# Will this change to a Trainium2 kernel pass its check?

The kernel runs 3 model parts in a row (falcon, hunyuan, whisper) on the 8 cores of one Trainium2 chip. It is written with Tile and Bass and kept as a source tree under src/, which a build step joins into one file. The check builds it, runs it in the instruction-level simulator with the race detector on, and compares the outputs with a reference. The source before the change passes.

## The change

~~~diff
--- a/src/hunyuan/ahead.py
+++ b/src/hunyuan/ahead.py
@@ -91,7 +91,7 @@
         k.stream.section("text", [plan_text(k)])
     last, ops = f.stored[2][1], {}
     for name, size, emit, free in (
-        ("small", 0.6, small, [f.down_pe[3, 2]]), ("text", 1.2, text, []), ("w_o", 4.0, w_o, []),
+        ("small", 0.6, small, [f.down_pe[3, 2]]), ("text", 2.6, text, []), ("w_o", 4.0, w_o, []),
         ("own_rows", 0.3, lambda: load_own_rows(k, k.nc.sync), [settled]),
         ("w_cq", 4.0, w_cq, [*turned, f.down_pe[3, 0]]),
     ):
--- a/src/hunyuan/plan.py
+++ b/src/hunyuan/plan.py
@@ -95,24 +95,22 @@
     turn_mix2(k, 0, 5)
     cross_values(k, 2, pt[2])
     pt.append(cross_turn(k, 3, p[3]))
+    part345 = k.keep("part345", [128, 33])
+    mod_matvec(k, wm345, k.cols, part345[:])
+    k.exchange.broadcast(k.m345[:], part345[:], repeat="R p t -> S p R t")
     accs = [k.bank("coacc", [128, 4, OWN], F32) for _ in range(3)]
     co_part(k, accs, 0, 5)
     cross_values(k, 3, pt[3])
     turn_mix2(k, 5, 8)
-    part345 = k.keep("part345", [128, 33])
-    mod_matvec(k, wm345, k.cols, part345[:])
-    k.exchange.broadcast(k.m345[:], part345[:], repeat="R p t -> S p R t")
     co_part(k, accs, 5, 8)
     turn_mix2(k, 8, KT)
     warm_pe(k, 1, 4)
+    mod_finish(k, k.m345[:, :, 0:2 * KT], k.modT[:, KT:3 * KT], k.vecT[:, KT:3 * KT])
+    prepare_up(k, 0, 3)
     co_part(k, accs, 8, KT)
-    mod_finish(k, k.m345[:, :, 2 * KT:3 * KT], k.modT[:, 3 * KT:4 * KT], k.vecT[:, 3 * KT:4 * KT])
-    split_gate(k)
 def ffn_up(k, load_next):
     nc = k.nc
     centre(k)
-    for g in (0, 4, 8):
-        gate_rows(k, g)
     for k0, k1 in ((0, 3), (3, KT)):
         k.exchange.broadcast(k.cAll[0][:, :, k0:k1, :], k.cT[:, 0, k0:k1, :], repeat="R p m t -> S p R m t")
     deviation(k)
@@ -122,8 +120,11 @@
     k.stream.after_arrival("w_down", k.wdn.loads(), k.rall[:])
     nc.scalar.preload_act_table(ACTF.Gelu_apprx_tanh)
     alloc_ffn(k)
-    mod_finish(k, k.m345[:, :, 0:2 * KT], k.modT[:, KT:3 * KT], k.vecT[:, KT:3 * KT])
-    prepare_up(k, 0, KT)
+    prepare_up(k, 3, KT)
+    mod_finish(k, k.m345[:, :, 2 * KT:3 * KT], k.modT[:, 3 * KT:4 * KT], k.vecT[:, 3 * KT:4 * KT])
+    split_gate(k)
+    for g in (0, 4, 8):
+        gate_rows(k, g)
     own_gate(k)
     load_next()
     up_first(k, {4: lambda: residual_rows(k)})
--- a/src/whisper/loads.py
+++ b/src/whisper/loads.py
@@ -27,6 +27,7 @@
     k.stream.section("whisper", [vectors(k), w_qkv, mem(0) + k.w_ck.loads(), mem(1, 2)])
 def load_rest(k):
     k.stream.section("whisper_rest", k.rest)
+    k.first += [tile[:] for tile in (k.w_oO, *k.mem[1:])]
 def vectors(k):
     rows = [
         ("rowsA", D, ("g_a", "b_a")), ("rowsB", D, ("g_c", "b_c", "g_m", "b_m")),
~~~

## Review

The diff moves mod_finish, prepare_up, split_gate and gate_rows across the end of the cross part and ffn_up in src/hunyuan/plan.py. This read asks what stands around both hunks: which calls precede the moved ones, and where the tile part345 is made.

~~~text
$ cat -n src/hunyuan/plan.py | sed -n '60,139p'
60	def to_x2(k):
61	    nc = k.nc
62	    k.rstd = k.keep("rstd", [128, OWN])
63	    k.qc = k.at("qc", [E, H, OWN], BF)
64	    k.cT = k.at("cT", [128, 2, KT, HALF], BF)
65	    k.x2rows = k.at("x2rows", [OWN, D], BF)
66	    k.rall = k.at("rall", [128, 8, OWN], F32)
67	    k.x2tok = k.at("x2tok", [128, NT, SL], BF)
68	    k.cAll = [k.at("cAll", [128, 8, KT, HALF], BF, plus=8448 * hf) for hf in range(2)]
69	    k.exchange.open(Block([k.m345, *k.cAll, k.rall, k.x2tok], 6))
70	    k.x2T = k.xpT
71	    alloc_cross(k)
72	    q2 = [cq_group(k, 0)]
73	    b0 = k.vcol["b_co"]
74	    nc.vector.tensor_tensor(k.x1T[:], k.x1T[:], spread(k.vecT[:, b0:b0 + KT], OWN), ALU.add)
75	    q2.append(cq_group(k, 1))
76	    cq_norm(k, 0, q2[0])
77	    q2.append(cq_group(k, 2))
78	    cq_norm(k, 1, q2[1])
79	    p, pt = [cross_scores(k, 0)], []
80	    q2.append(cq_group(k, 3))
81	    cq_norm(k, 2, q2[2])
82	    p.append(cross_scores(k, 1))
83	    pt.append(cross_turn(k, 0, p[0]))
84	    wm345, plan_m345 = plan_wmod(k, "wmod345", 33 * 128, 33 * 128)
85	    k.wup = Weight(k, "w_up", rows_apart(k.ins["w_up"]), KT, HID, 3)
86	    k.stream.after_arrival("wm345", [*plan_m345, *k.wup.loads()], k.Vall[:])
87	    p.append(cross_scores(k, 2))
88	    cross_values(k, 0, pt[0])
89	    cq_norm(k, 3, q2[3])
90	    pt.append(cross_turn(k, 1, p[1]))
91	    p.append(cross_scores(k, 3))
92	    cross_values(k, 1, pt[1])
93	    pt.append(cross_turn(k, 2, p[2]))
94	    warm_pe(k, 2, 2)
95	    turn_mix2(k, 0, 5)
96	    cross_values(k, 2, pt[2])
97	    pt.append(cross_turn(k, 3, p[3]))
98	    accs = [k.bank("coacc", [128, 4, OWN], F32) for _ in range(3)]
99	    co_part(k, accs, 0, 5)
100	    cross_values(k, 3, pt[3])
101	    turn_mix2(k, 5, 8)
102	    part345 = k.keep("part345", [128, 33])
103	    mod_matvec(k, wm345, k.cols, part345[:])
104	    k.exchange.broadcast(k.m345[:], part345[:], repeat="R p t -> S p R t")
105	    co_part(k, accs, 5, 8)
106	    turn_mix2(k, 8, KT)
107	    warm_pe(k, 1, 4)
108	    co_part(k, accs, 8, KT)
109	    mod_finish(k, k.m345[:, :, 2 * KT:3 * KT], k.modT[:, 3 * KT:4 * KT], k.vecT[:, 3 * KT:4 * KT])
110	    split_gate(k)
111	def ffn_up(k, load_next):
112	    nc = k.nc
113	    centre(k)
114	    for g in (0, 4, 8):
115	        gate_rows(k, g)
116	    for k0, k1 in ((0, 3), (3, KT)):
117	        k.exchange.broadcast(k.cAll[0][:, :, k0:k1, :], k.cT[:, 0, k0:k1, :], repeat="R p m t -> S p R m t")
118	    deviation(k)
119	    k.exchange.broadcast(k.rall[:], k.rstd[:], repeat="R p t -> S p R t")
120	    k.exchange.broadcast(k.cAll[1][:], k.cT[:, 1, :, :], repeat="R p m t -> S p R m t")
121	    k.wdn = Weight(k, "w_down", rows_apart(k.ins["w_down"]), HT, D, 2)
122	    k.stream.after_arrival("w_down", k.wdn.loads(), k.rall[:])
123	    nc.scalar.preload_act_table(ACTF.Gelu_apprx_tanh)
124	    alloc_ffn(k)
125	    mod_finish(k, k.m345[:, :, 0:2 * KT], k.modT[:, KT:3 * KT], k.vecT[:, KT:3 * KT])
126	    prepare_up(k, 0, KT)
127	    own_gate(k)
128	    load_next()
129	    up_first(k, {4: lambda: residual_rows(k)})
130	    for ht in range(HT):
131	        up_second(k, ht)
132	def down_tiles(k):
133	    k.recv = [k.at("recv", [128, 8, SL], BF, plus=2816 * i) for i in range(NT)]
134	    k.outg = [Rows(k.at("outg", [128, 8, SL], BF, plus=2816 * i)) for i in range(NT)]
135	    return [*k.recv, *k.outg]
~~~

Both hunks were shown: prepare_up(k, 0, 3) now runs before alloc_ffn, which stands at src/hunyuan/plan.py:124, and the matvec moves ahead of co_part. This grep, from those names in the diff, asks where prepare_up, mod_finish, mod_matvec, split_gate, gate_rows, own_gate, alloc_ffn and the helpers bank, keep and at are defined, among others.

~~~text
$ grep -rnE 'def (prepare_up|mod_finish|mod_matvec|split_gate|gate_rows|own_gate|alloc_ffn|alloc_cross|co_part|turn_mix2|plan_wmod|centre|deviation|cross_values|warm_pe|up_first|bank|keep|at|load_rest)\b' src
src/hunyuan/cross.py:43:def alloc_cross(k):
src/hunyuan/cross.py:110:def cross_values(k, g, pt):
src/hunyuan/cross.py:118:def turn_mix2(k, m0, m1):
src/hunyuan/cross.py:125:def co_part(k, accs, k0, k1):
src/hunyuan/norm2.py:9:def centre(k):
src/hunyuan/norm2.py:18:def deviation(k):
src/hunyuan/norm2.py:24:def split_gate(k):
src/hunyuan/norm2.py:30:def gate_rows(k, g):
src/hunyuan/norm2.py:38:def own_gate(k):
src/hunyuan/mod.py:28:def plan_wmod(k, key, c0, n, pieces=1):
src/hunyuan/mod.py:51:def mod_matvec(k, pieces, cols, part):
src/hunyuan/mod.py:54:def mod_finish(k, every, dst, bias):
src/hunyuan/ffn.py:7:def alloc_ffn(k):
src/hunyuan/ffn.py:13:def prepare_up(k, k0, k1):
src/hunyuan/ffn.py:36:def up_first(k, meanwhile):
src/hunyuan/context.py:13:def warm_pe(k, n, b):
src/whisper/loads.py:28:def load_rest(k):
src/common/arena.py:15:    def bank(self, name, shape, dtype, bank):
src/common/arena.py:50:    def at(self, key, shape, dtype, name=None, plus=0):
src/common/arena.py:52:    def keep(self, name, shape, dtype, frame=None):
src/common/arena.py:62:    def bank(self, key, shape, dtype, at=None, name=None):
src/common/context.py:30:    def keep(self, name, shape, dtype=F32, frame=None):
~~~

The diff also touches m345, modT, vecT and, in src/whisper/loads.py, the list k.first. This grep, from names in the diff and in the listing of plan.py, asks which lines of src name m345, k.first, wup, k.cols, w_oO, k.mem and k.rest.

~~~text
$ grep -rnE 'm345|k\.first\b|\.wup\b|w_oO|k\.rest\b|k\.mem\b|wm345|wmod345|k\.cols\b' src
src/hunyuan/plan.py:31:    k.m2, k.m345 = (k.keep(f"mall{n}", [128, 8, n]) for n in (11, 33))
src/hunyuan/plan.py:33:    k.cols = [block(j) for j in range(33)]
src/hunyuan/plan.py:36:        mod_matvec(k, k.wm2, k.cols[0:KT], part2[:])
src/hunyuan/plan.py:69:    k.exchange.open(Block([k.m345, *k.cAll, k.rall, k.x2tok], 6))
src/hunyuan/plan.py:84:    wm345, plan_m345 = plan_wmod(k, "wmod345", 33 * 128, 33 * 128)
src/hunyuan/plan.py:85:    k.wup = Weight(k, "w_up", rows_apart(k.ins["w_up"]), KT, HID, 3)
src/hunyuan/plan.py:86:    k.stream.after_arrival("wm345", [*plan_m345, *k.wup.loads()], k.Vall[:])
src/hunyuan/plan.py:103:    mod_matvec(k, wm345, k.cols, part345[:])
src/hunyuan/plan.py:104:    k.exchange.broadcast(k.m345[:], part345[:], repeat="R p t -> S p R t")
src/hunyuan/plan.py:109:    mod_finish(k, k.m345[:, :, 2 * KT:3 * KT], k.modT[:, 3 * KT:4 * KT], k.vecT[:, 3 * KT:4 * KT])
src/hunyuan/plan.py:125:    mod_finish(k, k.m345[:, :, 0:2 * KT], k.modT[:, KT:3 * KT], k.vecT[:, KT:3 * KT])
src/hunyuan/ffn.py:21:        w, s, last = k.wup.row(kt), k.s3[:, kt, :], kt == KT - 1
src/hunyuan/ffn.py:23:        nc.vector.tensor_scalar(k.wup.row(kt), k.wup.row(kt), k.modT[:, 2 * KT + kt:2 * KT + kt + 1], None, ALU.mult)
src/hunyuan/ffn.py:28:    k.wup.stationary(k.nc, up[:], lambda kt: k.cAll[hf][:, :, kt, :], block(ht), kts)
src/whisper/mlp.py:107:    for ap in k.first:
src/whisper/project.py:27:    tiles = [(k.w_oO[:, r, :], k.MO[:, r, :]) for r in range(NC)]
src/whisper/plan.py:41:    k.first += [t[:] for t in shared if t is not k.OUT]
src/whisper/loads.py:12:    k.mem = [k.ahead(f"mem{f}", [128, D], BF) for f in range(NF)]
src/whisper/loads.py:14:    k.w_oO = k.ahead("w_oO", [128, NC, CW], BF)
src/whisper/loads.py:21:        return [Load(k.mem[f], [(k.mem[f][:], memr[:, f])]) for f in fs]
src/whisper/loads.py:22:    w_o = [Load(k.w_oO, [(k.w_oO[:, 0::2], wo[0:128]), (k.w_oO[:, 1::2], wo[192:320])])]
src/whisper/loads.py:25:    k.rest = [mem(3, 4), w_o + mem(5), k.w_cq.loads() + k.w_cv.loads()]
src/whisper/loads.py:26:    k.first += [load.tile[:] for load in [*w_qkv, *k.w_ck.loads(), *k.w_cq.loads(), *k.w_cv.loads()]]
src/whisper/loads.py:29:    k.stream.section("whisper_rest", k.rest)
src/whisper/background.py:20:            k.last = turn(nc, [(pt[:, a, :], k.mem[f][:, 5 * half + a :: NK]) for a in range(5)], k.ident)
src/common/layout.py:36:    wmod345=R0, p=R4, cpt=R4 + 4096, mix2=R4 + 7168, mix2T=R4 + 9984, q2=R4 + 12096, x2b=R4 + 13632, csq=R4 + 15744,
~~~

The greps pointed to ffn.py:7-28 for alloc_ffn and prepare_up, which scales wup in place by modT and may start its sums there. This read asks which bank and tiles prepare_up writes, and which tiles alloc_ffn creates.

~~~text
$ cat -n src/hunyuan/ffn.py | sed -n '1,60p'
1	from src.common.base import ALU, AXX, BF, ENG, F32, block
2	from src.common.evacuate import ACT, copy, gelu, hi_lo
3	from src.common.ordering import scoped
4	from src.common.tensor import accumulate
5	from src.common.topology import arms
6	from src.hunyuan.config import D, HALF, HT, KT, NT, SL
7	def alloc_ffn(k):
8	    k.hid = k.at("hid", [128, HT, NT, 128], BF)
9	    k.u3 = k.ring("u3", [128, 8, HALF], F32, 3)
10	    k.t4 = k.ring("t4", [128, 4, SL], F32, 2)
11	    k.o = k.ring("o", [128, SL], BF, NT)
12	@scoped
13	def prepare_up(k, k0, k1):
14	    nc = k.nc
15	    if k0 == 0:
16	        s3 = k.s3 = k.keep("s3", [128, KT, 2], BF)
17	        hi_lo(nc, s3[:, :, 0], s3[:, :, 1], k.modT[:, KT:2 * KT])
18	        k.bps = k.bank("bps", [128, HT, 2], F32)
19	        k.bup = k.keep("bup", [128, HT])
20	    for kt in range(k0, k1):
21	        w, s, last = k.wup.row(kt), k.s3[:, kt, :], kt == KT - 1
22	        accumulate(nc, [(k.bps[:, ht, :], w[:, block(ht)], s, ht == 0 and kt == 0, last) for ht in range(HT)])
23	        nc.vector.tensor_scalar(k.wup.row(kt), k.wup.row(kt), k.modT[:, 2 * KT + kt:2 * KT + kt + 1], None, ALU.mult)
24	    if k1 == KT:
25	        nc.vector.tensor_reduce(k.bup[:], k.bps[:], AXX, ALU.add)
26	        nc.vector.tensor_tensor(k.bup[:], k.bup[:], k.vecT[:, k.vcol["b_up"]:k.vcol["b_up"] + HT], ALU.add)
27	def up_matmul(k, up, hf, ht, kts=None):
28	    k.wup.stationary(k.nc, up[:], lambda kt: k.cAll[hf][:, :, kt, :], block(ht), kts)
29	def up_finish(k, up, hf, ht):
30	    nc = k.nc
31	    u = k.u3.next()
32	    nc.vector.tensor_tensor(u[:], up[:], k.rall[:, :, HALF * hf:HALF * hf + HALF], ALU.mult)
33	    dst = k.hid[:, ht, 3 * hf:3 * hf + 3, :].rearrange("p i (r j) -> p r i j", r=8)
34	    gelu(nc, dst, u[:].rearrange("p r (i j) -> p r i j", j=16), k.bup[:, ht:ht + 1])
35	@scoped
36	def up_first(k, meanwhile):
37	    ups = [k.bank("up", [128, 8, HALF], F32) for ht in range(HT)]
38	    for kt in range(KT):
39	        for ht in range(HT):
40	            up_matmul(k, ups[ht], 0, ht, [kt])
41	        if kt in meanwhile:
42	            meanwhile[kt]()
43	    for ht in range(HT):
44	        up_finish(k, ups[ht], 0, ht)
45	@scoped
46	def up_second(k, ht):
47	    up = k.bank("up", [128, 8, HALF], F32)
48	    up_matmul(k, up, 1, ht)
49	    up_finish(k, up, 1, ht)
50	class Down:
51	    def __init__(self, k):
52	        self.k, self.parts = k, {}
53	        self.units = {f"D{tt}{c}": (lambda tt=tt, c=c: self.chunk(tt, c)) for tt in range(NT) for c in range(3)}
54	    def chunk(self, tt, c):
55	        k, nc = self.k, self.k.nc
56	        if c == 0:
57	            at = ("part", 2816 * tt) if tt < 3 else ("recv", 2816 * (tt - 3))
58	            self.parts[tt] = k.at(at[0], [128, D], BF, "part", plus=at[1])
59	        part, cols = self.parts[tt], slice(512 * c, min(512 * c + 512, D))
60	        d = k.bank("dn", [128, 512], F32)[:, 0:cols.stop - cols.start]
~~~

The key wmod345=R0 was shown at src/common/layout.py:36, so addresses are set in that file. This read asks where the keys qc, cT and w_up and the banks of coacc, up and prepare_up are placed.

~~~text
$ cat -n src/common/layout.py | sed -n '1,75p'
1	KB = 1024
2	END = 207 * KB + 512
3	SHARED = (209920, END)
4	FALCON = dict(
5	    w_up0=0, w_up1=16 * KB,
6	    x_late=0,
7	    h_in=16 * KB,
8	    w_o=32 * KB,
9	    mix_in=48 * KB,
10	    outbuf=32 * KB,
11	    own=76 * KB,
12	    h2=64 * KB,
13	    x2=80 * KB,
14	    mix_src=88 * KB,
15	    x=92 * KB, xn=100 * KB, h=108 * KB, w_qkv=124 * KB, v=148 * KB, ka=153 * KB, qa=161 * KB, pt=169 * KB,
16	    mix=181 * KB, junk=182 * KB,
17	    w_up2=92 * KB, w_up3=108 * KB, w_down1=124 * KB, w_down2=140 * KB, recv=156 * KB, part=168 * KB,
18	    rest=181 * KB,
19	)
20	FALCON_KEPT = [(189 * KB, SHARED[0])]
21	FALCON_BANKS = dict(acc=(0, 1), s0=(2,), s1=(3,), st=(4,), pv=(6, 7))
22	R4 = 0
23	R0 = R4 + 24640
24	R5 = R0 + 32768
25	E1 = R5 + 13824
26	R2 = E1 + 21440
27	R1 = R2 + 34144
28	R3 = R1 + 30976
29	E2 = R3 + 16896
30	E3 = E2 + 23904
31	HUNYUAN = dict(
32	    wmod01=R2, bm01r=R2 + 11264, wqkv=R2 + 16896, bqkvr=R2 + 28512, cond=R2 + 29568, hrows=R2 + 29920,
33	    bqkv=R2 - 1056, sq=R2 - 1568, ss=R2 - 1184, hT=R2, zn=R2 + 30048, wmod2=R3, z=R3 + 5632,
34	    w_o=R1, w_cq=R0, w_co=R2, qT=R4, kT=R4 + 3072, V=R4 + 6144, pt=R4 + 8288, mix=R4 + 22112,
35	    memx=R0 + 8128, wckv=R5 + 8192,
36	    wmod345=R0, p=R4, cpt=R4 + 4096, mix2=R4 + 7168, mix2T=R4 + 9984, q2=R4 + 12096, x2b=R4 + 13632, csq=R4 + 15744,
37	    qc=R5, cT=R5 + 3072, x2rows=R5 + 5184, rall=R5 + 8000, x2tok=R5 + 11072, cAll=R3,
38	    w_up=R1, part=R1 + 16896, w_down=R0, gate=R0 + 16896, hid=R0 + 22528,
39	    t4=R4, o=R4 + 5632, xb=R4 + 7168, u3=R4 + 17856, recv=R2, outg=R2 + 16896,
40	)
41	EARLY = [(E1, R2 - 1568), (E2, E3)]
42	HUNYUAN_KEPT = [(E3, SHARED[0])]
43	HUNYUAN_BANKS = dict(
44	    condT=(5,), modps=(6, 7, 3), b01ps=(5,), bqkvps=(6,), turnh=(4,), turnv=(0,),
45	    tp=(4, 5, 6, 7),
46	    se=(0, 1, 2, 0, 1, 5), s=(0, 1), st=(2, 4), row=(7,), pv=(6,),
47	    xot=(1, 2), mxt=(3,), acc=(0, 1, 2),
48	    cacc=(0, 1), cs=(3, 4, 7, 3, 0, 1, 4, 7), css=(2,), ctp=(5,), cpv=(6,), m2t=(2,), coacc=(0, 1, 7),
49	    mean=(3,), var=(4,), gps=(5, 6, 5), bps=(7,), xps=(6, 7),
50	    up=(0, 1, 2, 3, 4, 5), dn=(0, 1, 2, 3, 4, 0, 1, 2, 3, 4, 0, 1, 2, 3, 4, 0, 1, 0),
51	)
52	WHISPER = dict(memT=R1, w_up=R0, w_down=R2, w_coO=R0 + 22528, w_coC=R0 + 25088)
53	WHISPER_EARLY = [(E1, R2), (E2, E3), (R4 + 9280, R4 + 17856)]
54	WHISPER_BESIDE = [(R3, E2), (R1 + 15360, R1 + 16896), (R5, R5 + 11072), (R4 + 17856, R0), (R0 + 31744, R5),
55	                  (R1 + 25344, R3), (R0 + 16896, R0 + 22528)]
56	WHISPER_BEHIND = [(R1 + 16896, R1 + 25344), (R0 + 26368, R0 + 31744), (R0 + 12800, R0 + 16896), (R4, R4 + 9280),
57	                  (R2 + 12800, R2 + 16896), (R2 + 19712, R1)]
58	WHISPER_KEPT = WHISPER_BESIDE + WHISPER_BEHIND
59	WHISPER_BANKS = dict(
60	    lnA=(5,), hT=(7, 5), b_qkv=(2,), xres=(3,), qk=(6,), v=(7,),
61	    qkT=(5,), qkcT=(7,), s=(6, 5, 7), sPT=(6,), smix=(5,),
62	    memT=(0, 1), kv=(2, 3, 4), kv_late=(6, 7),
63	    x=(5, 6), gram=(7,),
64	    cqrows=(0,), cqgb=(5,), cq=(7,), cqT=(7,), cqcT=(5,),
65	    cs=(0, 3), PT=(0, 3, 1, 4), norm=(0,), co=(2,), coc=(5,),
66	    upgb=(4,), x2t=(7,), up=(0, 1, 2, 3, 4), dn=(7, 5, 0), ln3=(6,), red=(4,),
67	)
68	def _apart(what, spans):
69	    spans = sorted(spans)
70	    for (_, end), (start, _) in zip(spans, spans[1:]):
71	        assert end <= start, (what, end, start)
72	def _of(places, **sizes):
73	    return [(places[key], places[key] + size) for key, size in sizes.items()]
74	def check():
75	    for kept in (FALCON_KEPT, HUNYUAN_KEPT + EARLY, WHISPER_KEPT + WHISPER_EARLY):
~~~

The grep placed co_part at src/hunyuan/cross.py:125, cross_values at 110 and turn_mix2 at 118. This read asks which engines and banks they take, and what co_part leaves behind it when its last k-range ends.

~~~text
$ cat -n src/hunyuan/cross.py | sed -n '90,150p'
90	        for j in range(2):
91	            h = 4 * g + i + j
92	            nc.tensor.matmul(s[:, j, :], k.qc[0:E, h, :], k.Kall[0:E, h // 2, h % 2, :], start=True, stop=True)
93	        row_max(nc, neg[:, i:i + 2], s[:], negate=True)
94	        sc.append(s)
95	    nc.vector.tensor_tensor(neg[:], neg[:], k.rq[:, 4 * g:4 * g + 4], ALU.mult)
96	    p = k.p.next()
97	    for i in range(4):
98	        h = 4 * g + i
99	        exp_rows(nc, p[:, i, :], sc[i // 2][:, i % 2, :], neg[:, i:i + 1], k.rq[:, h:h + 1])
100	    return p
101	@scoped
102	def cross_turn(k, g, p):
103	    nc = k.nc
104	    tp = k.bank("ctp", [128, 8, OWN], BF)
105	    turn(nc, [(tp[:, 2 * i + j, :], p[:, i, block(j)]) for i in range(4) for j in range(2)], k.ident)
106	    pt = k.cpt.next()
107	    copy(nc, DVE, pt[:], tp[:])
108	    return pt
109	@scoped
110	def cross_values(k, g, pt):
111	    nc = k.nc
112	    pv = k.bank("cpv", [OWN, 4, E + 1], F32)
113	    for i in range(4):
114	        h = 4 * g + i
115	        chain(nc, pv[:, i, :], [(pt[:, 2 * i + j, :], k.Vall[:, h // 2, j, h % 2, :]) for j in range(2)])
116	    divide_by_sums(nc, k.mix2[:, 4 * g:4 * g + 4, :], pv, k.crec.next()[:])
117	@scoped
118	def turn_mix2(k, m0, m1):
119	    nc = k.nc
120	    m2 = k.mix2[:].rearrange("p h e -> p (h e)")
121	    tp = k.bank("m2t", [128, 8, OWN], BF)
122	    turn(nc, [(tp[:, m - m0, :], m2[:, block(m)]) for m in range(m0, m1)], k.ident)
123	    copy(nc, DVE, k.mix2T[:, m0:m1, :], tp[:, 0:m1 - m0, :])
124	@scoped
125	def co_part(k, accs, k0, k1):
126	    for g in range(0, KT, 4):
127	        n = min(4, KT - g)
128	        slots = []
129	        for mm in range(n):
130	            for kt in range(k0, k1):
131	                w, opens = k.wco.row(kt)[:, block(g + mm)], mm == 0 and kt == 0
132	                slots.append((accs[g // 4][:, mm, :], w, k.mix2T[:, kt, :], opens, kt == KT - 1))
133	        accumulate(k.nc, slots)
134	        if k1 == KT:
135	            co_finish(k, accs[g // 4], g, n)
136	def co_finish(k, acc, g, n):
137	    nc = k.nc
138	    nc.vector.tensor_tensor(k.x2T[:, g:g + n, :], acc[:, 0:n, :], k.x1T[:, g:g + n, :], ALU.add)
139	    copy(nc, ACT, k.x2b[:, g:g + n, :], k.x2T[:, g:g + n, :])
~~~

The reads showed coacc on banks 0, 1, 7 and bps on bank 7 (src/common/layout.py:48-49), so prepare_up now opens bps while accs[2] still sums. Other hazards are the earlier modps, gate rows meeting hid or up, and wup scaled earlier. The first grep named src/common/arena.py: how does bank release a shared bank?

~~~text
$ cat -n src/common/arena.py | sed -n '1,80p'
1	from src.common.base import bytes_of
2	from src.common.layout import END
3	BANK = 2048
4	class Arena:
5	    def __init__(self, tc, stack):
6	        self.sbuf = stack.enter_context(tc.sbuf_pool(name="arena", bufs=1))
7	        self.psum = stack.enter_context(tc.psum_pool(name="banks", bufs=1))
8	        self.serial = 0
9	    def _name(self, name):
10	        self.serial += 1
11	        return f"{name}_{self.serial}"
12	    def tile(self, name, shape, dtype, offset):
13	        assert offset + bytes_of(shape, dtype) <= END, (name, shape, offset)
14	        return self.sbuf.tile(list(shape), dtype, name=self._name(name), offset=offset)
15	    def bank(self, name, shape, dtype, bank):
16	        return self.psum.tile(list(shape), dtype, name=self._name(name), offset=BANK * bank)
17	class Frame:
18	    def __init__(self, arena, spans):
19	        self.arena, self.spans = arena, [list(span) for span in spans]
20	    def take(self, size):
21	        for span in self.spans:
22	            if span[0] + size <= span[1]:
23	                span[0] += size
24	                return span[0] - size
25	        raise MemoryError(f"{size} bytes, left: {self.spans}")
26	    def tile(self, name, shape, dtype):
27	        return self.arena.tile(name, shape, dtype, self.take(bytes_of(shape, dtype)))
28	class Ring:
29	    def __init__(self, arena, name, shape, dtype, offset=0, n=1, banks=None):
30	        self.arena, self.name, self.shape, self.dtype = arena, name, shape, dtype
31	        self.offset, self.banks, self.turn = offset, banks, 0
32	        self.n = n if banks is None else len(banks)
33	    def next(self):
34	        k, self.turn = self.turn % self.n, self.turn + 1
35	        if self.banks is not None:
36	            return self.arena.bank(self.name, self.shape, self.dtype, self.banks[k])
37	        return self.arena.tile(self.name, self.shape, self.dtype, self.offset + k * bytes_of(self.shape, self.dtype))
38	class Turns:
39	    def __init__(self, tiles):
40	        self.tiles, self.turn = tiles, 0
41	    def next(self):
42	        self.turn += 1
43	        return self.tiles[(self.turn - 1) % len(self.tiles)]
44	class Memory:
45	    def __init__(self, arena, places, kept, banks, **frames):
46	        self.arena, self.places, self.banks = arena, places, banks
47	        self.kept = Frame(arena, kept)
48	        self.frames = {name: Frame(arena, spans) for name, spans in frames.items()}
49	        self.taken = dict.fromkeys(banks, 0)
50	    def at(self, key, shape, dtype, name=None, plus=0):
51	        return self.arena.tile(name or key, shape, dtype, self.places[key] + plus)
52	    def keep(self, name, shape, dtype, frame=None):
53	        return self.frame(frame).tile(name, shape, dtype)
54	    def frame(self, name):
55	        return self.kept if name is None else self.frames[name]
56	    def ring(self, key, shape, dtype, n=1, frame=None):
57	        if key in self.banks:
58	            return Ring(self.arena, key, shape, dtype, banks=self.banks[key])
59	        if key in self.places:
60	            return Ring(self.arena, key, shape, dtype, self.places[key], n)
61	        return Ring(self.arena, key, shape, dtype, self.frame(frame).take(n * bytes_of(shape, dtype)), n)
62	    def bank(self, key, shape, dtype, at=None, name=None):
63	        if at is None:
64	            banks = self.banks[key]
65	            at = banks[self.taken[key] % len(banks)]
66	            self.taken[key] += 1
67	        return self.arena.bank(name or key, shape, dtype, at)
~~~

The bank clash at src/common/layout.py:48-49 depends on the release rule and on whether a function marked scoped keeps order. This grep, from the import of scoped at src/hunyuan/ffn.py:3, asks where that decorator and accumulate are defined and whether src names a release.

~~~text
$ grep -rnE 'def (scoped|accumulate|chain|hi_lo)\b|release|tile_pool|\.tile\(|priority' src
src/whisper/plan.py:51:    down.tile(0)
src/whisper/plan.py:52:    down.tile(1)
src/whisper/plan.py:58:    down.tile(2)
src/whisper/plan.py:61:    down.tile(3)
src/common/evacuate.py:21:def hi_lo(nc, hi, lo, x):
src/common/arena.py:14:        return self.sbuf.tile(list(shape), dtype, name=self._name(name), offset=offset)
src/common/arena.py:16:        return self.psum.tile(list(shape), dtype, name=self._name(name), offset=BANK * bank)
src/common/arena.py:27:        return self.arena.tile(name, shape, dtype, self.take(bytes_of(shape, dtype)))
src/common/arena.py:37:        return self.arena.tile(self.name, self.shape, self.dtype, self.offset + k * bytes_of(self.shape, self.dtype))
src/common/arena.py:51:        return self.arena.tile(name or key, shape, dtype, self.places[key] + plus)
src/common/arena.py:53:        return self.frame(frame).tile(name, shape, dtype)
src/common/tensor.py:1:def chain(nc, out, pairs, first=True, last=True):
src/common/tensor.py:5:def accumulate(nc, slots):
src/common/constants.py:7:        self.ident = self.frame.tile("ident", [P, P], BF)
src/common/constants.py:16:            self.tiles[name] = self.frame.tile(name, shape, dtype)
src/common/planner.py:42:    def accumulate(self, tag, steps, prio, after=None, scope=None):
src/common/ordering.py:14:def scoped(stage):
~~~

Arena.bank places each tile at a fixed offset in one pool (src/common/arena.py:15-16, 62-67), with no release of its own. This grep, from the offset argument there, asks where docs state what a tile overlapping an older, still used tile waits for.

~~~text
$ grep -rnE 'overlap|offset=|released|last (use|access|reader)|deadlock' docs
(library or docs, not printed)
~~~

The scoped decorator was shown at src/common/ordering.py:14, and prepare_up and co_part carry it. This read asks whether it ties the order of instructions or the lifetime of tiles such as bps and coacc.

~~~text
$ cat -n src/common/ordering.py | sed -n '1,50p'
1	from concourse import mybir
2	def wait_for(tc, inst, after, reason):
3	    info = mybir.DependencyInfo(mybir.DependencyClass.Sync, mybir.DependencyReason.DATA)
4	    tc.add_manual_dep(inst.ins, after.ins.name, info, reason=reason)
5	def no_order(tc, inst, earlier, reason):
6	    tc.declare_no_dep(inst.ins, earlier if isinstance(earlier, str) else earlier.ins, reason=reason)
7	def hold(engine, ap):
8	    return engine.keepalive_nop([engine.lower_ap(ap)])
9	def under(nc, tag, emit):
10	    def run():
11	        with nc.named_scope(tag):
12	            return emit()
13	    return run
14	def scoped(stage):
15	    def run(k, *args, **kw):
16	        tag = stage.__name__ + "_".join(str(a) for a in args if isinstance(a, (int, str)))
17	        with k.nc.named_scope(tag):
18	            return stage(k, *args, **kw)
19	    return run
~~~

The decorator at src/common/ordering.py:14-19 wraps the call in nc.named_scope; no wait is written there. The docs grep pointed to docs/trainium-docs/programming-models/02-tile.md:48-65 for tiles placed by offset. This read asks whether using an older tile after a new one has overwritten its bytes is refused, made to wait, or goes unreported.

~~~text
$ cat -n docs/trainium-docs/programming-models/02-tile.md | sed -n '28,75p'
(library or docs, not printed)
~~~

Line 48 of 02-tile.md says that a tile placed by offset is not written for the first time until the final use of the tiles written before it on the same bytes. Line 62 names one refused case, a single instruction with its input in one tile and its output in another over the same bytes. This grep, from tc at src/common/arena.py:5, asks whether src lets the scheduler reorder the tensor engine past prepare_up.

~~~text
$ grep -rnE 'manual_schedule|TileContext|[sS]chedul|in_order|tc\.[a-z_]+\(|reuse_waits|no_order\(' src
src/main.py:5:from src.schedule import run
src/hunyuan/attention.py:4:from src.common.planner import in_order
src/hunyuan/attention.py:75:    in_order("E00 R1 M200 E01 M210 M201 E02 M211 M202 E10 M212 V00 R2 M300 E11 V01 M310 M301 E12 M311 V02", jobs)
src/hunyuan/attention.py:76:    in_order("M302 E20 M312 V10 R3 E21 V11 E22 V12 X0 E30 V20 E31 V21 E32 L V22 V30 V31 V32 X1", jobs)
src/whisper/mlp.py:112:    no_order(k.tc, own, k.mark["cleared"], "ordered through rstd")
src/common/evacuate.py:29:            self.sems[engine] = self.tc.alloc_semaphore("drain_" + engine)
src/common/evacuate.py:37:        with self.tc.tile_critical(name=name, done=done):
src/common/arena.py:6:        self.sbuf = stack.enter_context(tc.sbuf_pool(name="arena", bufs=1))
src/common/arena.py:7:        self.psum = stack.enter_context(tc.psum_pool(name="banks", bufs=1))
src/common/stream.py:13:        self.ring = [tc.alloc_semaphore(f"stream{i}") for i in range(RING)]
src/common/stream.py:23:        with nc.named_scope("load_" + name), self.tc.tile_critical(name="load_" + name, done=done):
src/common/exchange.py:35:        opened = self.tc.collective(replica_groups=CHIP, sems=block.slots, shared_outs=[t[:] for t in block.tiles])
src/common/context.py:16:        stack.enter_context(tc.manual_schedule())
src/common/planner.py:114:def in_order(words, jobs):
src/common/ordering.py:4:    tc.add_manual_dep(inst.ins, after.ins.name, info, reason=reason)
src/common/ordering.py:5:def no_order(tc, inst, earlier, reason):
src/common/ordering.py:6:    tc.declare_no_dep(inst.ins, earlier if isinstance(earlier, str) else earlier.ins, reason=reason)
src/falcon/attention.py:43:                        no_order(k.tc, one, writer, "junk is never read")
~~~

The grep showed tc.manual_schedule at src/common/context.py:16, so instructions likely stay in emission order; its text was not read. The cycle then stands: bps waits for the last use of accs[2] on bank 7, which is emitted after it. The moved matvec, the gate rows and the k.first addition stay open. What does the check report?

## Verdict

1. The change puts prepare_up(k, 0, 3) before co_part(k, accs, 8, KT). It also moves the matvec, the gate steps and adds whisper tiles to k.first.
2. Banks: coacc=(0, 1, 7) and bps=(7,) at src/common/layout.py:48-49. Three coacc tiles are made at plan.py:98, and Memory.bank deals them in order (arena.py:62-67), so accs[2] is bank 7. co_part uses accs[g // 4] for g in steps of four.
3. Before: co_part(8, KT), whose co_finish reads each acc (cross.py:134-138), was emitted at plan.py:108, ahead of prepare_up at 126. bps waited only for earlier instructions.
4. Now: prepare_up with k0 == 0 makes bps and writes it with accumulate (ffn.py:18-22) while accs[2] holds partial sums. Tile holds back the first write of a tile placed by offset until the final use of the tiles written before it on the same bytes (02-tile.md:48). That last use, the add of co_finish, needs the sums of co_part(8, KT), which are emitted after the bps sums on the same engine, likely the tensor engine.
5. src/common/context.py:16 enters tc.manual_schedule, so the scheduler likely may not move co_part forward. scoped wraps the call in nc.named_scope and writes no wait (ordering.py:14-19). The bps sums wait for co_finish, and co_finish waits behind them: a cycle.
6. Open: the modps bank of the earlier matvec, gate rows after alloc_ffn, and k.first. The cycle outweighs them, since the build likely stops on it.

Forecast: deadlock.

## The check

~~~text
tile_stack_falcon_hunyuan_whisper.py: 51 modules, 3524 lines
E   concourse.bass_interp.DeadlockException: Deadlock detected!
E   Tile bps_626_12747 (needed by I-12749, InstMatmult from src/common/tensor.py:7) is waiting for a slot of tag 'offset=14336 bytes=2048 bufs=1 align_bytes=32' of pool 'banks' (bufs=1); all of that tag's slots are held by coacc_619_12623.
E   If the tiles on a line above must be live at the same time, raise bufs= for their tag or give some of them another tag.
E   If tiles on the same bytes must be live at the same time, give one of them other bytes, for example with offset= or a larger ring window.
Core 0 deadlocked waiting for tile slot bps_626_12747 (space=PSUM, bytes=262144, tag=Some("offset=14336 bytes=2048 bufs=1 align_bytes=32_banks_98")) in I-12749
(cores stuck: [0]; every core's waits and its program are in check.log)
1 failed
~~~

## Finding the cause

The check reported a slot deadlock: bps_626 waits for offset 14336, which is 7 times 2048, held by coacc_619. That fits the forecast cycle. This read, from split_gate and gate_rows in the diff, asks which banks and tiles those steps take.

~~~text
$ cat -n src/hunyuan/norm2.py | sed -n '1,60p'
1	import concourse.bass as bass
2	from src.common.base import ALU, BF, F32
3	from src.common.evacuate import ACT, copy, hi_lo, spread
4	from src.common.norms import rsqrt_act
5	from src.common.ordering import scoped
6	from src.common.tensor import chain, turn
7	from src.hunyuan.config import D, HALF, KT, OWN, SL
8	@scoped
9	def centre(k):
10	    nc = k.nc
11	    mean = k.bank("mean", [128, OWN], F32)
12	    chain(nc, mean[:], [(k.ones[:, 0:128], k.x2b[:, m, :]) for m in range(KT)])
13	    for hf in range(2):
14	        ts = slice(HALF * hf, HALF * hf + HALF)
15	        total = mean[:, ts].unsqueeze(1).to_broadcast([128, KT, HALF])
16	        nc.vector.scalar_tensor_tensor(k.cT[:, hf, :, :], total, -1.0 / D, k.x2T[:, :, ts], ALU.mult, ALU.add)
17	@scoped
18	def deviation(k):
19	    nc = k.nc
20	    nc.vector.tensor_tensor(k.csq[:], k.cT[:], k.cT[:], ALU.mult)
21	    var = k.bank("var", [128, OWN], F32)
22	    chain(nc, var[:], [(k.ones[:, 0:128], k.csq[:, :, m, :]) for m in range(KT)])
23	    rsqrt_act(nc, k.rstd[:], var[:], 1.0 / D, k.eps)
24	def split_gate(k):
25	    nc = k.nc
26	    k.gate = k.at("gate", [128, D], F32)
27	    k.m5 = k.keep("m5", [128, KT, 2], BF)
28	    hi_lo(nc, k.m5[:, :, 0], k.m5[:, :, 1], k.modT[:, 3 * KT:4 * KT])
29	@scoped
30	def gate_rows(k, g):
31	    nc = k.nc
32	    n = min(4, KT - g)
33	    ps = k.bank("gps", [128, 4, 128], F32)
34	    for i in range(n):
35	        chain(nc, ps[:, i, :], [(k.m5[:, g + i, j:j + 1].to_broadcast([128, 128]), k.ident[:]) for j in range(2)])
36	    copy(nc, ACT, k.gate[:, 128 * g:128 * (g + n)], ps[:, 0:n, :].rearrange("p a b -> p (a b)"))
37	@scoped
38	def own_gate(k):
39	    pid = k.core.on(k.nc.scalar)
40	    k.gsl = k.keep("gsl", [128, SL])
41	    copy(k.nc, ACT, k.gsl[:], k.gate[:, bass.ds(pid * SL, SL)])
42	@scoped
43	def residual_rows(k):
44	    nc = k.nc
45	    gb = k.keep("gb5", [128, KT])
46	    b0 = k.vcol["b_down"]
47	    nc.vector.tensor_tensor(gb[:], k.modT[:, 3 * KT:4 * KT], k.vecT[:, b0:b0 + KT], ALU.mult)
48	    xb = k.at("xb", [128, KT, OWN], BF)
49	    nc.vector.tensor_tensor(xb[:], k.x2T[:], spread(gb[:], OWN), ALU.add)
50	    for m0, m1 in ((0, 6), (6, KT)):
51	        tp = k.bank("xps", [128, 8, 128], BF)
52	        turn(nc, [(tp[0:OWN, m - m0, :], xb[:, m, :]) for m in range(m0, m1)], k.ident)
53	        copy(nc, ACT, k.x2rows[:, 128 * m0:128 * m1], tp[0:OWN, 0:m1 - m0, :].rearrange("p a b -> p (a b)"))
54	    k.exchange.broadcast(k.x2tok[:], k.x2rows[:], rearrange="R (t j) (S n) -> S (R j) t n", sizes={"j": 16, "n": SL})
~~~

The bank table at src/common/layout.py:44-49 lists modps=(6, 7, 3), and mod_matvec is at src/hunyuan/mod.py:51. This read asks which bank and engines the moved matvec and mod_finish take, the hazard left open earlier.

~~~text
$ cat -n src/hunyuan/mod.py | sed -n '24,70p'
24	            nc.vector.tensor_tensor(t[rows, col], t[rows, col], c[0][rows, col], ALU.mult)
25	        hi_lo(nc, k.sil[:, :, 0], k.sil[:, :, 1], t[:])
26	    nc.vector.memset(t[:], 0.0)
27	    return [("pe", 0.3, columns), ("act", 1.8, tanh), ("dve", 0.7, multiply)]
28	def plan_wmod(k, key, c0, n, pieces=1):
29	    m = n // pieces
30	    src, out, plan, late = k.ins["w_mod"], [], [], []
31	    for i in range(pieces):
32	        wa = k.at(key, [128, m], BF, plus=4 * i * m)
33	        wb = k.at(key, [48, m], BF, plus=4 * i * m + 2 * m)
34	        cols = slice(c0 + i * m, c0 + i * m + m)
35	        plan.append(Load(wa, [(wa[:], src[0:128, cols])]))
36	        late.append(Load(wb, [(wb[:], src[128:176, cols])]))
37	        out.append((wa, wb))
38	    return out, plan + late
39	def matvec_steps(k, pieces, cols, part):
40	    nc, n, ps = k.nc, len(cols), []
41	    def multiply():
42	        ps.append(k.bank("modps", [128, len(pieces) * n, 2], F32))
43	        for half, rows in ((0, 128), (1, 48)):
44	            accumulate(nc, [(ps[0][:, i * n + j, :], w[half][:, c], k.sil[0:rows, half, :], i + j + half == 0, half == 1)
45	                               for i, w in enumerate(pieces) for j, c in enumerate(cols)])
46	    return [
47	        ("pe", 0.062 * len(pieces) * n, multiply),
48	        ("dve", 0.3, lambda: nc.vector.tensor_reduce(part, ps[0][:], AXX, ALU.add)),
49	    ]
50	@scoped
51	def mod_matvec(k, pieces, cols, part):
52	    for _, _, emit in matvec_steps(k, pieces, cols, part):
53	        emit()
54	def mod_finish(k, every, dst, bias):
55	    nc = k.nc
56	    nc.vector.tensor_reduce(dst, every.rearrange("p r t -> p t r"), AXX, ALU.add)
57	    nc.vector.tensor_tensor(dst, dst, bias, ALU.add)
~~~

The table at src/common/layout.py:43-51 also gives bank 5 to ctp, gps and up. This grep, from the bank calls shown in cross.py and ffn.py, asks where src/hunyuan asks for banks and where warm_pe names one by number.

~~~text
$ grep -rnE 'bank\(|ring\(|warm_pe\(' src/hunyuan
src/hunyuan/cross.py:44:    k.p = k.ring("p", [OWN, 4, M_TXT], BF, 2)
src/hunyuan/cross.py:45:    k.cpt = k.ring("cpt", [128, 8, OWN], BF, 2)
src/hunyuan/cross.py:48:    k.q2 = k.ring("q2", [E, 4, OWN], BF, 2)
src/hunyuan/cross.py:51:    k.cneg = k.ring("cneg", [OWN, 4], F32, 2)
src/hunyuan/cross.py:52:    k.crec = k.ring("crec", [OWN, 4], F32, 2)
src/hunyuan/cross.py:54:    k.cacc = k.ring("cacc", [128, 4, OWN], F32)
src/hunyuan/cross.py:55:    k.csps = k.ring("cs", [OWN, 2, M_TXT], F32)
src/hunyuan/cross.py:79:    ss = k.bank("css", [OWN, 4], F32)
src/hunyuan/cross.py:104:    tp = k.bank("ctp", [128, 8, OWN], BF)
src/hunyuan/cross.py:112:    pv = k.bank("cpv", [OWN, 4, E + 1], F32)
src/hunyuan/cross.py:121:    tp = k.bank("m2t", [128, 8, OWN], BF)
src/hunyuan/norm2.py:11:    mean = k.bank("mean", [128, OWN], F32)
src/hunyuan/norm2.py:21:    var = k.bank("var", [128, OWN], F32)
src/hunyuan/norm2.py:33:    ps = k.bank("gps", [128, 4, 128], F32)
src/hunyuan/norm2.py:51:        tp = k.bank("xps", [128, 8, 128], BF)
src/hunyuan/plan.py:52:    k.u = k.ring("u", [128, 4, OWN], F32, 2, "early")
src/hunyuan/plan.py:56:    warm_pe(k, 3, 7)
src/hunyuan/plan.py:94:    warm_pe(k, 2, 2)
src/hunyuan/plan.py:101:    accs = [k.bank("coacc", [128, 4, OWN], F32) for _ in range(3)]
src/hunyuan/plan.py:107:    warm_pe(k, 1, 4)
src/hunyuan/vectors.py:25:        ps.append(k.bank("b01ps", [128, 22], F32))
src/hunyuan/vectors.py:39:        ps.append(k.bank("bqkvps", [128, 2, 512], F32))
src/hunyuan/vectors.py:56:        ps.append(k.bank("turnh", [128, 32], BF))
src/hunyuan/vectors.py:68:    ps = k.bank("turnv", [128, 96], BF)
src/hunyuan/mod.py:14:        c.append(k.bank("condT", [128, 2], F32))
src/hunyuan/mod.py:42:        ps.append(k.bank("modps", [128, len(pieces) * n, 2], F32))
src/hunyuan/attention.py:9:    k.sps = k.ring("s", [128, 512], F32)
src/hunyuan/attention.py:10:    k.stps = k.ring("st", [128, 2, 512], F32)
src/hunyuan/attention.py:11:    k.pt = k.ring("pt", [128, NT, 384], BF, 3)
src/hunyuan/attention.py:12:    k.mix = k.ring("mix", [128, 3, SL], BF, 2)
src/hunyuan/attention.py:13:    k.neg = k.ring("neg", [128, 3, 2], F32, 4)
src/hunyuan/attention.py:14:    k.negb = k.ring("negb", [128, 3], BF, 4)
src/hunyuan/attention.py:15:    k.rec = k.ring("rec", [128, 3], F32, 2)
src/hunyuan/attention.py:30:    row = k.bank("row", [128, 384], F32)
src/hunyuan/attention.py:47:        u["pv"] = k.bank("pv", [128, 3, E + 1], F32)
src/hunyuan/attention.py:70:            score_max(k, k.units[n], i, 1, range(512, T), k.bank("se", [128, 512], F32))
src/hunyuan/ffn.py:9:    k.u3 = k.ring("u3", [128, 8, HALF], F32, 3)
src/hunyuan/ffn.py:10:    k.t4 = k.ring("t4", [128, 4, SL], F32, 2)
src/hunyuan/ffn.py:11:    k.o = k.ring("o", [128, SL], BF, NT)
src/hunyuan/ffn.py:18:        k.bps = k.bank("bps", [128, HT, 2], F32)
(57 lines in all)
~~~

The diff adds w_oO and mem tiles to k.first, and the earlier grep showed src/whisper/mlp.py:107 looping over that list. This read asks what is done with each entry there.

~~~text
$ cat -n src/whisper/mlp.py | sed -n '90,125p'
90	    for m in range(NM - 1):
91	        for b in range(3):
92	            add(b, m)
93	    outs = [(k.y3, k.y3[:, lo:hi, :], dn[b][:]) for b, (lo, hi) in enumerate(parts)]
94	    last = [(lambda b=b: add(b, NM - 1), dn[b], (DVE, ACT, DVE)[b], *outs[b]) for b in range(3)]
95	    k.drain.run("down", [k.hid, k.w_down.chunks[0][0]], last)
96	def exchange_partials(k):
97	    src = k.y3[:].rearrange("p j t -> p (j t)")
98	    k.exchange.broadcast(k.Y3[:], src, "local", rearrange="R (S s) f -> S (R s) f", sizes=dict(s=16))
99	def reduce_columns(k):
100	    nc = k.nc
101	    ps = k.bank("red", [T, CW], F32)
102	    for j in range(NK):
103	        nc.tensor.matmul(ps[:, j::NK], lhsT=k.Y3[:, T * j : T * j + T], rhs=k.every16[:], start=True, stop=True)
104	    k.yc = k.keep("yc", [T, CW], BF)
105	    nc.vector.tensor_tensor(out=k.yc[:], in0=ps[:], in1=k.res3[:], op=ALU.add)
106	def settle_exit(k):
107	    for ap in k.first:
108	        hold(k.nc.sync, ap)
109	def gather_output(k):
110	    nc = k.nc
111	    own = copy(nc, DVE, k.OUT[:, 0, :], k.yc[:])
112	    no_order(k.tc, own, k.mark["cleared"], "ordered through rstd")
113	    k.OUT.to_rank0(k.exchange, k.yc[:])
114	    settle_exit(k)
115	    for queue, first in ((nc.scalar, 4), (nc.sync, 0)):
116	        k.OUT.store(queue, k.out[:, CW * first : CW * (first + 4)], first, 4)
~~~

gate_rows and the matvec come from norm2.py and mod.py: gps is on 5, 6, 5 and modps on 6, 7, 3, so none of these is bank 2. settle_exit holds each tile of k.first at the exit. This read asks what warm_pe, called in plan.py with bank numbers 2 and 4, does.

~~~text
$ cat -n src/hunyuan/context.py | sed -n '1,50p'
1	from src.common.arena import Memory
2	from src.common.context import Context
3	from src.common.layout import EARLY, HUNYUAN, HUNYUAN_BANKS, HUNYUAN_KEPT
4	from src.hunyuan.config import EPS
5	class Hunyuan(Context):
6	    def __init__(self, program):
7	        memory = Memory(program.arena, HUNYUAN, HUNYUAN_KEPT, HUNYUAN_BANKS, early=EARLY)
8	        super().__init__(program, "hunyuan", 1, memory)
9	    def start(self):
10	        self.ones = self.consts.ones(self.nc.vector)
11	        self.eps = self.consts.eps(EPS, self.nc.vector)
12	        self.modT = self.keep("modT", [128, 66])
13	def warm_pe(k, n, b):
14	    k.warm(n, b, k.ones)
~~~

A new bank for bps also has to satisfy any check made on the bank table in src/common/layout.py. This grep, from HUNYUAN_BANKS at line 43 there, asks where the bank tables are read, and where ffn_up and load_rest are called, so that other work in the same window is seen.

~~~text
$ grep -rnE '_BANKS|ffn_up\(|load_rest|load_next|bps\b|\.taken|def check|check\(\)' src
src/hunyuan/plan.py:111:def ffn_up(k, load_next):
src/hunyuan/plan.py:129:    load_next()
src/hunyuan/ffn.py:18:        k.bps = k.bank("bps", [128, HT, 2], F32)
src/hunyuan/ffn.py:22:        accumulate(nc, [(k.bps[:, ht, :], w[:, block(ht)], s, ht == 0 and kt == 0, last) for ht in range(HT)])
src/hunyuan/ffn.py:25:        nc.vector.tensor_reduce(k.bup[:], k.bps[:], AXX, ALU.add)
src/hunyuan/context.py:3:from src.common.layout import EARLY, HUNYUAN, HUNYUAN_BANKS, HUNYUAN_KEPT
src/hunyuan/context.py:7:        memory = Memory(program.arena, HUNYUAN, HUNYUAN_KEPT, HUNYUAN_BANKS, early=EARLY)
src/whisper/plan.py:10:from src.whisper.loads import late_weights, load_rest
src/whisper/plan.py:57:    load_rest(k)
src/whisper/loads.py:28:def load_rest(k):
src/whisper/context.py:4:from src.common.layout import WHISPER, WHISPER_BANKS, WHISPER_EARLY, WHISPER_KEPT
src/whisper/context.py:9:        memory = Memory(program.arena, WHISPER, WHISPER_KEPT, WHISPER_BANKS, early=WHISPER_EARLY)
src/schedule.py:22:    hunyuan.ffn_up(h, load_next=lambda: load_whisper(w))
src/common/arena.py:49:        self.taken = dict.fromkeys(banks, 0)
src/common/arena.py:65:            at = banks[self.taken[key] % len(banks)]
src/common/arena.py:66:            self.taken[key] += 1
src/common/layout.py:21:FALCON_BANKS = dict(acc=(0, 1), s0=(2,), s1=(3,), st=(4,), pv=(6, 7))
src/common/layout.py:43:HUNYUAN_BANKS = dict(
src/common/layout.py:49:    mean=(3,), var=(4,), gps=(5, 6, 5), bps=(7,), xps=(6, 7),
src/common/layout.py:59:WHISPER_BANKS = dict(
src/common/layout.py:74:def check():
src/common/context.py:13:        check()
src/falcon/context.py:5:from src.common.layout import FALCON, FALCON_BANKS, FALCON_KEPT
src/falcon/context.py:9:        super().__init__(program, "falcon", 0, Memory(program.arena, FALCON, FALCON_KEPT, FALCON_BANKS))
src/falcon/context.py:10:        self.plan = Planner(self.tc, self.exchange, {tag: len(banks) for tag, banks in FALCON_BANKS.items()})
~~~

The message gave one wait; the log may hold the waits of other instructions. This grep, from bps and coacc in that message, asks which instructions stand in check.log around the two tiles and whether a second tile waits there.

~~~text
$ grep -rnE 'waiting for|bps_626|coacc_619|Deadlock' check.log
6:Core 0, ins I-12750, InstMatmult from src/common/tensor.py:7 deadlocked waiting for instruction I-12749, InstMatmult from src/common/tensor.py:7 to start in instruction I-12750
7:Core 0, ins I-12751, InstMatmult from src/common/tensor.py:7 deadlocked waiting for instruction I-12749, InstMatmult from src/common/tensor.py:7 to start in instruction I-12751
8:Core 0, ins I-12751, InstMatmult from src/common/tensor.py:7 deadlocked waiting for instruction I-12750, InstMatmult from src/common/tensor.py:7 to start in instruction I-12751
9:Core 0, ins I-12752, InstMatmult from src/common/tensor.py:7 deadlocked waiting for instruction I-12749, InstMatmult from src/common/tensor.py:7 to start in instruction I-12752
10:Core 0, ins I-12752, InstMatmult from src/common/tensor.py:7 deadlocked waiting for instruction I-12751, InstMatmult from src/common/tensor.py:7 to start in instruction I-12752
11:Core 0, ins I-12752, InstMatmult from src/common/tensor.py:7 deadlocked waiting for instruction I-12750, InstMatmult from src/common/tensor.py:7 to start in instruction I-12752
12:Core 0, ins I-12753, InstMatmult from src/common/tensor.py:7 deadlocked waiting for instruction I-12749, InstMatmult from src/common/tensor.py:7 to start in instruction I-12753
13:Core 0, ins I-12753, InstMatmult from src/common/tensor.py:7 deadlocked waiting for instruction I-12751, InstMatmult from src/common/tensor.py:7 to start in instruction I-12753
14:Core 0, ins I-12753, InstMatmult from src/common/tensor.py:7 deadlocked waiting for instruction I-12752, InstMatmult from src/common/tensor.py:7 to start in instruction I-12753
15:Core 0, ins I-12753, InstMatmult from src/common/tensor.py:7 deadlocked waiting for instruction I-12750, InstMatmult from src/common/tensor.py:7 to start in instruction I-12753
16:Core 0, ins I-12754, InstMatmult from src/common/tensor.py:7 deadlocked waiting for instruction I-12749, InstMatmult from src/common/tensor.py:7 to start in instruction I-12754
17:Core 0, ins I-12754, InstMatmult from src/common/tensor.py:7 deadlocked waiting for instruction I-12751, InstMatmult from src/common/tensor.py:7 to start in instruction I-12754
18:Core 0, ins I-12754, InstMatmult from src/common/tensor.py:7 deadlocked waiting for instruction I-12753, InstMatmult from src/common/tensor.py:7 to start in instruction I-12754
19:Core 0, ins I-12754, InstMatmult from src/common/tensor.py:7 deadlocked waiting for instruction I-12750, InstMatmult from src/common/tensor.py:7 to start in instruction I-12754
20:Core 0, ins I-12754, InstMatmult from src/common/tensor.py:7 deadlocked waiting for instruction I-12752, InstMatmult from src/common/tensor.py:7 to start in instruction I-12754
21:Core 0, ins I-12755, InstTensorScalarPtr from src/hunyuan/ffn.py:23 deadlocked waiting for instruction I-12751, InstMatmult from src/common/tensor.py:7 to complete in instruction I-12755
[cut]
~~~

The log listed matmuls of tensor.py:7 waiting on I-12749 and the scaling at ffn.py:23 waiting on I-12751, one of those matmuls; in the lines printed there was no second tile. schedule.py:22 was shown calling ffn_up. This read asks whether other work is emitted between the cross part and ffn_up.

~~~text
$ cat -n src/schedule.py | sed -n '1,50p'
1	from src.common.exchange import Block
2	from src.falcon import plan as falcon
3	from src.falcon.context import Falcon
4	from src.hunyuan import plan as hunyuan
5	from src.hunyuan.ahead import plan_ahead, receive
6	from src.hunyuan.context import Hunyuan
7	from src.hunyuan.ffn import Down
8	from src.whisper import plan as whisper
9	from src.whisper.context import Whisper
10	from src.whisper.loads import load_first as load_whisper
11	def run(program):
12	    f, h, w = Falcon(program), Hunyuan(program), Whisper(program)
13	    falcon.up_to_gelu(f)
14	    def ahead(*args):
15	        hunyuan.take_rows(h, f.outbuf, f.out)
16	        return plan_ahead(h, *args)
17	    falcon.down_and_out(f, lambda: receive(h), lambda: hunyuan.plan_first(h), ahead)
18	    hunyuan.to_self_attention(h)
19	    hunyuan.load_w_co(h, lambda: falcon.store_last(f))
20	    hunyuan.to_x1(h)
21	    hunyuan.to_x2(h)
22	    hunyuan.ffn_up(h, load_next=lambda: load_whisper(w))
23	    tiles = [*hunyuan.down_tiles(h), *whisper.receive_tiles(w)]
24	    program.exchange.open(Block(tiles, 13 + 20))
25	    whisper.take_rows(w, h.outg[0])
26	    whisper.start(w)
27	    down = Down(h)
28	    whisper.to_x1(w, down)
29	    whisper.to_cross_mix(w, down)
30	    whisper.to_output(w)
~~~

warm_pe at src/hunyuan/context.py:13-14 only forwards to k.warm, which decides whether bank 2 or 4 stays busy. This grep, from that name, asks where warm is defined.

~~~text
$ grep -rnE 'def warm\b|\.warm\(|"warm|'"'"'warm|warm_' src
src/hunyuan/plan.py:8:from src.hunyuan.context import warm_pe
src/hunyuan/plan.py:56:    warm_pe(k, 3, 7)
src/hunyuan/plan.py:94:    warm_pe(k, 2, 2)
src/hunyuan/plan.py:107:    warm_pe(k, 1, 4)
src/hunyuan/context.py:13:def warm_pe(k, n, b):
src/hunyuan/context.py:14:    k.warm(n, b, k.ones)
src/whisper/context.py:18:    k.warm(n, bank, k.zeros)
src/common/tensor.py:14:def warm(nc, n, outs, operand):
src/common/context.py:34:    def warm(self, n, bank, operand):
src/common/context.py:35:        warm(self.nc, n, [self.bank("warm", [P, 512], F32, at=bank)[:]], operand)
src/falcon/constants.py:16:    def warm_up(count):
src/falcon/constants.py:17:        junk = k.acc("st", (P, 2, 4, P), name="warm_up")
src/falcon/constants.py:20:        name, {"pe": (mm_us(P, count), lambda: warm_up(count))}, [k.ready_ident, *after], prio
src/falcon/constants.py:24:    op("warm_up", {"pe": (7.0, lambda: warm_up(74))}, [k.ready_ident], prio=-1)
src/falcon/ln1.py:95:            after = k.keep_warm("warm_v", 16, [k.last_pe], 20.4)
src/falcon/ln1.py:108:    k.keep_warm("warm_k", 8, [k.turned], 19.9)
src/falcon/ln1.py:113:    project(0, at, after=k.keep_warm("warm_q", 16, [turned], 0.6))
~~~

schedule.py:21-22 showed to_x2 and ffn_up emitted back to back; warm was located at src/common/context.py:34-35 but what it leaves in a bank was not read further. Bank 2 serves css, m2t and warm_pe before bps, and up after it. Does the build pass with bps on bank 2?

The message names bps_626 waiting for offset 14336, which is 7 times 2048 (bank 7), held by coacc_619. The bank table gives coacc=(0, 1, 7) and bps=(7,) at src/common/layout.py:48-49. accs[2], made before, holds partial sums until co_part(k, accs, 8, KT) adds the last ones and co_finish reads them (cross.py:134-138). The change put prepare_up(k, 0, 3) in src/hunyuan/plan.py before that co_part, so the first bps matmul, from accumulate at ffn.py:22, needs the release of coacc. The release comes after the add of co_finish, which needs the matmuls of that co_part, emitted after the bps matmuls. With tc.manual_schedule (context.py:16) the tensor engine likely keeps that order, so each waits for the other. Before the change, prepare_up came after co_finish.

~~~diff
--- a/src/common/layout.py
+++ b/src/common/layout.py
@@ -46,7 +46,7 @@
     se=(0, 1, 2, 0, 1, 5), s=(0, 1), st=(2, 4), row=(7,), pv=(6,),
     xot=(1, 2), mxt=(3,), acc=(0, 1, 2),
     cacc=(0, 1), cs=(3, 4, 7, 3, 0, 1, 4, 7), css=(2,), ctp=(5,), cpv=(6,), m2t=(2,), coacc=(0, 1, 7),
-    mean=(3,), var=(4,), gps=(5, 6, 5), bps=(7,), xps=(6, 7),
+    mean=(3,), var=(4,), gps=(5, 6, 5), bps=(2,), xps=(6, 7),
     up=(0, 1, 2, 3, 4, 5), dn=(0, 1, 2, 3, 4, 0, 1, 2, 3, 4, 0, 1, 2, 3, 4, 0, 1, 0),
 )
 WHISPER = dict(memT=R1, w_up=R0, w_down=R2, w_coO=R0 + 22528, w_coC=R0 + 25088)
~~~

The check likely passes. bps on bank 2 likely waits for the last m2t copy, emitted earlier, and is reduced at ffn.py:25 before up_first takes bank 2. Between them mean, var and gps use banks 3, 4, 5 and 6. The holds that the change adds to k.first remain the weaker risk.

~~~text
tile_stack_falcon_hunyuan_whisper.py: 51 modules, 3524 lines
Relative error of output 0 in the simulator: 4.741e-03
Relative error of output 1 in the simulator: 5.486e-03
Relative error of output 2 in the simulator: 7.072e-03
1 passed
~~~

## Why

In src/common/layout.py the third coacc tile and bps had bank 7. The change emitted prepare_up(k, 0, 3) in src/hunyuan/plan.py before co_part(k, accs, 8, KT). The first bps matmul then needed that bank while the third coacc tile still awaited sums emitted later and the read in co_finish. Tile's scheduler stopped the build with bps_626 waiting at offset 14336, held by coacc_619. Moving bps alone to bank 2, with the rest of the change kept, passed the check, so the shared bank was what stopped the build.

In these runs, opening bps on bank 7 between two co_part steps that add to the coacc tile there failed, whereas opening it there after the last co_part, as in the source before the change, or on bank 2 between those steps, held.

Read before the verdict: src/hunyuan/plan.py:60-139, src/hunyuan/ffn.py:1-60, src/common/layout.py:1-75, src/hunyuan/cross.py:90-150, src/common/arena.py:1-80, src/common/ordering.py:1-50, docs/trainium-docs/programming-models/02-tile.md:28-75.
